# Will this change to a Trainium2 kernel pass its check?

The kernel runs 3 model parts in a row (siglip, confl, internlm) on the 8 cores of one Trainium2 chip. It is written with Tile and Bass and kept as a source tree under src/, which a build step joins into one file. The check builds it, runs it in the instruction-level simulator with the race detector on, and compares the outputs with a reference. The source before the change passes.

## The change

~~~diff
--- a/src/common/mlp.py
+++ b/src/common/mlp.py
@@ -8,6 +8,7 @@
     t.wait_ge(*loaded)
     for m, rows in enumerate(sizes):
         ps = a.f32((n + m) % 2, 256)
+        free(nc, s, (n + m) % 2)
         if n + m > 1:
             t.wait_ge(s.up_act, n + m - 1)
         for c in range(K):
@@ -18,7 +19,10 @@
         hooks.get(m, lambda: None)()
 def pieces(D):
     return [(u, lo, min(512, D - lo)) for u in range(2) for lo in range(0, D, 512)]
-def steps(nc, a, s, h, n, D, lhs, sizes, w, ready, loaded, dve=(), later=None):
+def free(nc, s, bank):
+    if bank in s.pieces:
+        nc.tensor.wait_ge(*s.pieces.pop(bank))
+def steps(nc, a, s, h, n, D, lhs, sizes, w, ready, loaded, dve=(), later=None, banks=(2, 3)):
     t, part, count = nc.tensor, a[f"part{h}"], len(pieces(D)) // 2
     def copied(q):
         mine = sum(p in dve for p in range(q))
@@ -26,12 +30,10 @@
     def step(q, u, lo, cols):
         if q == 0:
             t.wait_ge(*loaded)
-            t.wait_ge(s.dn_act, n[1])
-            t.wait_ge(s.dn_dve, n[2])
-        ps, on_dve = a.f32(2 + q % 2, cols), q in dve
-        if q > 1:
-            before = copied(q - 1)
-            t.wait_ge(*((s.dn_dve, before[1]) if q - 2 in dve else (s.dn_act, before[0])))
+        bank = banks[(n[0] + q) % len(banks)]
+        free(nc, s, bank)
+        ps, on_dve = a.f32(bank, cols), q in dve
+        s.pieces[bank] = (s.dn_dve, copied(q + 1)[1]) if on_dve else (s.dn_act, copied(q + 1)[0])
         for m, rows in enumerate(sizes):
             if q == 0 or (u == 1 and lo == 0):
                 t.wait_ge(*ready[m] if q == 0 else ready[-1])
--- a/src/common/sems.py
+++ b/src/common/sems.py
@@ -15,5 +15,6 @@
             setattr(self, n, [tc.alloc_semaphore(f"{n}{h}") for h in range(2)])
         for n in REMOTE:
             setattr(self, n, tc.alloc_semaphore(n, fresh=True))
+        self.pieces = {}
         self.gat, self.sct = (self.gat0, self.gat1), ((self.sct00, self.sct01), (self.sct10, self.sct11))
 
--- a/src/confl/attn.py
+++ b/src/confl/attn.py
@@ -19,5 +19,5 @@
     chain.collect(nc, a, s, 0, k0, 1.0, True)
 def project(nc, a, s, stream, h, outs, pieces):
     lhs = lambda m, u: a["mixT"][:, 0, h * 256 + u * 128 : h * 256 + u * 128 + 128]
-    return mlp.steps(nc, a, s, h, pieces, D, lhs, [128], a["cw_o"], [(s.at_x, outs + 2 * h + 2)], stream.at(plan.WO), (1, 3))
+    return mlp.steps(nc, a, s, h, pieces, D, lhs, [128], a["cw_o"], [(s.at_x, outs + 2 * h + 2)], stream.at(plan.WO), (1, 3), banks=(2, 3, 0, 1))
 
--- a/src/confl/conv.py
+++ b/src/confl/conv.py
@@ -56,11 +56,11 @@
         h = t // 2
         v.tensor_scalar(a["cn"][:, t, :], a.f32(CV[t], 128), tot[:, 0, t : t + 1], rs[:, t : t + 1], ALU.subtract, ALU.mult).then_inc(s.cv_dve, 1)
         nc.tensor.wait_ge(s.cv_dve, n + 1)
-        nc.tensor.transpose(a.b16(5 + h, 256)[:, (t % 2) * 128 : (t % 2) * 128 + 128], a["cn"][:, t, :], a["ident"][:, :]).then_inc(s.cv_tr, 1)
+        nc.tensor.transpose(a.b16(2 + h, 256)[:, (t % 2) * 128 : (t % 2) * 128 + 128], a["cn"][:, t, :], a["ident"][:, :]).then_inc(s.cv_tr, 1)
         if t % 2:
             nc.scalar.wait_ge(s.cv_tr, n + 1)
-            nc.scalar.activation(a["mixT"][:, 0, h * 256 : h * 256 + 256], a.b16(5 + h, 256), ACT.Silu, bias=vec("b_dw"), scale=vec("g_dw")).then_inc(s.cv_act, 1)
+            nc.scalar.activation(a["mixT"][:, 0, h * 256 : h * 256 + 256], a.b16(2 + h, 256), ACT.Silu, bias=vec("b_dw"), scale=vec("g_dw")).then_inc(s.cv_act, 1)
 def project(nc, a, s, stream, h, pieces, hooks):
     lhs = lambda m, u: a["mixT"][:, 0, h * 256 + u * 128 : h * 256 + u * 128 + 128]
-    mlp.down(mlp.steps(nc, a, s, h, pieces, D, lhs, [128], a["cw_pw2"], [(s.cv_act, 2 - h)], stream.at(plan.PW2), (1, 3)), hooks)
+    mlp.down(mlp.steps(nc, a, s, h, pieces, D, lhs, [128], a["cw_pw2"], [(s.cv_act, 2 - h)], stream.at(plan.PW2), (1, 3), banks=CV), hooks)
 
--- a/src/confl/qkv.py
+++ b/src/confl/qkv.py
@@ -1,5 +1,5 @@
 from concourse import mybir
-from src.common import tokens
+from src.common import mlp, tokens
 from src.common.exchange import ARRIVE
 from src.confl import plan
 from src.confl.config import K, SCALE
@@ -7,7 +7,7 @@
 ACT = mybir.ActivationFunctionType
 ACC, SWAP, VT = (0, 1, 4), (7, 2), 3
 ORDER = ((0, 1), (1, 0))
-def project(nc, a, s, stream, h, arrived, copies, vec, hooks={}):
+def project(nc, a, s, stream, h, arrived, vec, hooks={}):
     t, v, hall, w = nc.tensor, nc.vector, a[f"hall{h}"], a["cw_qkv"]
     cols = slice(h * 256, h * 256 + 256)
     t.wait_ge(s.gat[h], ARRIVE * arrived)
@@ -26,8 +26,8 @@
         else:
             nc.scalar.wait_ge(s.rot_pe, 6 * h + 3)
             nc.scalar.activation(a["vraw"][:, h, :], a.f32(ACC[2], 256), ACT.Identity, bias=vec("b_v")).then_inc(s.rot_act, 1)
-    t.wait_ge(s.dn_act, copies[0])
-    t.wait_ge(s.dn_dve, copies[1])
+    for b in (SWAP[1], VT):
+        mlp.free(nc, s, b)
     for i in ORDER[h]:
         t.wait_ge(s.rot_dve, 4 * h + i + 1)
         t.matmul(a.f32(SWAP[i], 256), a["swap"][:, :], (a["qraw"], a["kraw"])[i][:, cols], start=True, stop=True).then_inc(s.rot_pe, 1)
--- a/src/schedule.py
+++ b/src/schedule.py
@@ -1,6 +1,6 @@
 from concourse import mybir
 from src import prologue
-from src.common import outputs, own, plan, vectors
+from src.common import mlp, outputs, own, plan, vectors
 from src.common.arena import Arena
 from src.common.sems import Sems
 from src.common.stream import Stream
@@ -48,7 +48,7 @@
     tables.turn(nc, a, s)
     warm(nc, a, 3, 4)
     up1 = lambda h, hooks: ff.up(nc, a, s, stream, h, "f1", 10 + 4 * h, 3, C("b_f1up"), cplan.F1UP, hooks)
-    down1 = lambda h, hooks: ff.down(nc, a, s, stream, h, "f1", 10 + 4 * h, (24 + 4 * h, 16 + 4 * h, 8), cplan.F1DOWN, hooks)
+    down1 = lambda h, hooks: ff.down(nc, a, s, stream, h, "f1", 10 + 4 * h, (24 + 4 * h, 20 + 4 * h, 4), cplan.F1DOWN, hooks)
     up1(0, {2: lambda: take(1), 3: lambda: go(1, 1, 0)})
     down1(0, {0: lambda: out(1, 1)})
     nc.tensor.wait_ge(s.tab_dve, 3)
@@ -61,17 +61,17 @@
     own.seed(nc, a, s, 1, 2, 256)
     nc.tensor.wait_ge(s.kt_act, 2)
     warm(nc, a, 5, 4)
-    cqkv.project(nc, a, s, stream, 0, 4, (24, 8), C1, {0: lambda: got(1, 2, 0.5, True), 1: lambda: go(1, 2, 1)})
+    cqkv.project(nc, a, s, stream, 0, 4, C1, {0: lambda: got(1, 2, 0.5, True), 1: lambda: go(1, 2, 1)})
     out(1, 2)
     cqkv.rotate(nc, a, s, 0)
     warm(nc, a, 12, 5)
-    cqkv.project(nc, a, s, stream, 1, 4, (24, 8), C1)
+    cqkv.project(nc, a, s, stream, 1, 4, C1)
     table(nc, a, ACT.Exp, 2)
     cqkv.rotate(nc, a, s, 1)
     keep(1, 2)
     for h in range(2):
         outputs.send(nc, s, full[0], a[f"y0_{h}"][:, :], h, s.yout0)
-    attn.run(nc, a, s, stream, 8, 4, (32, 24, 8), 3)
+    attn.run(nc, a, s, stream, 8, 4, (32, 28, 4), 3)
     table(nc, a, ACT.Sigmoid, 3)
     go(0, 3, 2)
     out(0, 3)
@@ -82,8 +82,8 @@
     out(1, 3)
     key(2)
     keep(1, 3)
-    nc.tensor.wait_ge(s.dn_act, 28)
-    nc.tensor.wait_ge(s.dn_dve, 12)
+    for b in range(4):
+        mlp.free(nc, s, b)
     warm(nc, a, 5, 2)
     conv.glu(nc, a, s, stream, 0, 5, C1)
     warm(nc, a, 4, 2)
@@ -94,11 +94,12 @@
     iqkv.angles(nc, a)
     for c in (3, 4):
         keys.chunk(nc, a, s, stream, c, (2, 3))
+    for h in range(2):
+        own.seed(nc, a, s, h, 4, 256)
+    nc.tensor.wait_ge(s.kt_act, 10)
     conv.norm(nc, a, s, C1)
-    nc.tensor.wait_ge(s.kt_act, 10)
     for j, h in enumerate((1, 0)):
-        conv.project(nc, a, s, stream, h, (40 + 4 * j, 28 + 2 * j, 12 + 2 * j), {})
-        own.seed(nc, a, s, h, 4, 256)
+        conv.project(nc, a, s, stream, h, (40 + 4 * j, 32 + 2 * j, 8 + 2 * j), {})
     nc.tensor.wait_ge(s.cv_dve, 4)
     for h in (1, 0):
         got(h, 4, 1.0, True)
@@ -107,11 +108,9 @@
         for c in (5, 6) if h else ():
             key(c)
         keep(h, 4)
-    nc.tensor.wait_ge(s.dn_act, 32)
-    nc.tensor.wait_ge(s.dn_dve, 16)
     warm(nc, a, 5, 2)
     up2 = lambda j, h, hooks: ff.up(nc, a, s, stream, h, "f2", 18 + 4 * j, 6, C("b_f2up"), cplan.F2UP, hooks)
-    down2 = lambda j, h, hooks, later=None: ff.down(nc, a, s, stream, h, "f2", 18 + 4 * j, (48 + 4 * j, 32 + 4 * j, 16), cplan.F2DOWN, hooks, later)
+    down2 = lambda j, h, hooks, later=None: ff.down(nc, a, s, stream, h, "f2", 18 + 4 * j, (48 + 4 * j, 36 + 4 * j, 12), cplan.F2DOWN, hooks, later)
     for t in range(2):
         iqkv.fold(nc, a, s, stream, C(f"ilm_g{t}"), t)
     up2(0, 1, {})
--- a/src/siglip/attn.py
+++ b/src/siglip/attn.py
@@ -16,5 +16,5 @@
 def project(nc, a, s, stream, h):
     lhs = lambda m, u: a["mixT"][:, m, h * 256 + u * 128 : h * 256 + u * 128 + 128]
     ready = [(s.at_x, 2 * h + 1), (s.at_x, 2 * h + 2)]
-    return mlp.steps(nc, a, s, h, (6 * h, 2 * h, 4 * h), D, lhs, [128, 128], a["sw_o"], ready, stream.at(plan.WO), (1, 2, 4, 5))
+    return mlp.steps(nc, a, s, h, (6 * h, 4 * h, 2 * h), D, lhs, [128, 128], a["sw_o"], ready, stream.at(plan.WO), (1, 4), banks=(2, 3, 0, 1))
 
--- a/src/siglip/ff.py
+++ b/src/siglip/ff.py
@@ -11,5 +11,5 @@
     lhs = lambda m, u: a[f"hid{h}"][0 : FF[m], m, u * 128 : u * 128 + 128]
     ready = [(s.up_act, 5 * h + m + 1) for m in range(5)]
     nc.tensor.wait_ge(*stream.at(plan.DOWN_T))
-    mlp.down(mlp.steps(nc, a, s, h, (12 + 6 * h, 4 + 6 * h, 8), D, lhs, FF, a["sw_down"], ready, stream.at(plan.DOWN)), hooks)
+    mlp.down(mlp.steps(nc, a, s, h, (12 + 6 * h, 8 + 6 * h, 4), D, lhs, FF, a["sw_down"], ready, stream.at(plan.DOWN)), hooks)
 
~~~

## Review

The change replaces fixed counts on dn_act and dn_dve with a table s.pieces that holds, per PSUM bank, the last copy to wait for. This read is to show how src/common/mlp.py fills and waits on banks before the change, and which counts each piece increments.

~~~text
$ cat -n src/common/mlp.py | sed -n '1,75p'
1	from concourse import mybir
2	from src.common import exchange, tokens
3	from src.common.exchange import ARRIVE
4	ACT = mybir.ActivationFunctionType
5	def up(nc, a, s, h, n, K, w, sizes, func, bias, arrived, loaded, hooks):
6	    t, hall, hid = nc.tensor, a[f"hall{h}"], a[f"hid{h}"]
7	    t.wait_ge(s.gat[h], ARRIVE * arrived)
8	    t.wait_ge(*loaded)
9	    for m, rows in enumerate(sizes):
10	        ps = a.f32((n + m) % 2, 256)
11	        if n + m > 1:
12	            t.wait_ge(s.up_act, n + m - 1)
13	        for c in range(K):
14	            i = t.matmul(ps[0:rows, :], w(c, m), tokens.half(hall, c), start=c == 0, stop=c == K - 1)
15	        i.then_inc(s.up_pe, 1)
16	        nc.scalar.wait_ge(s.up_pe, n + m + 1)
17	        nc.scalar.activation(hid[0:rows, m, :], ps[0:rows, :], func, bias=bias(m)[0:rows, 0:1]).then_inc(s.up_act, 1)
18	        hooks.get(m, lambda: None)()
19	def pieces(D):
20	    return [(u, lo, min(512, D - lo)) for u in range(2) for lo in range(0, D, 512)]
21	def steps(nc, a, s, h, n, D, lhs, sizes, w, ready, loaded, dve=(), later=None):
22	    t, part, count = nc.tensor, a[f"part{h}"], len(pieces(D)) // 2
23	    def copied(q):
24	        mine = sum(p in dve for p in range(q))
25	        return n[1] + q - mine, n[2] + mine
26	    def step(q, u, lo, cols):
27	        if q == 0:
28	            t.wait_ge(*loaded)
29	            t.wait_ge(s.dn_act, n[1])
30	            t.wait_ge(s.dn_dve, n[2])
31	        ps, on_dve = a.f32(2 + q % 2, cols), q in dve
32	        if q > 1:
33	            before = copied(q - 1)
34	            t.wait_ge(*((s.dn_dve, before[1]) if q - 2 in dve else (s.dn_act, before[0])))
35	        for m, rows in enumerate(sizes):
36	            if q == 0 or (u == 1 and lo == 0):
37	                t.wait_ge(*ready[m] if q == 0 else ready[-1])
38	            i = t.matmul(ps, lhs(m, u), w[0:rows, m, lo : lo + cols], start=m == 0, stop=m == len(sizes) - 1)
39	        i.then_inc(s.dn_pe, 1)
40	        eng = nc.vector if on_dve else nc.scalar
41	        eng.wait_ge(s.dn_pe, n[0] + q + 1)
42	        out = part[:, u, lo : lo + cols]
43	        (eng.tensor_copy(out, ps) if on_dve else eng.copy(out, ps)).then_inc(s.dn_dve if on_dve else s.dn_act, 1)
44	        if q % count == count - 1:
45	            send = lambda: scatter(nc, a, s, h, u, D, copied(q + 1))
46	            send() if later is None else later.append(send)
47	    return [lambda q=q, p=p: step(q, *p) for q, p in enumerate(pieces(D))]
48	def down(todo, hooks):
49	    for q, step in enumerate(todo):
50	        step()
51	        hooks.get(q, lambda: None)()
52	def scatter(nc, a, s, h, u, D, copies):
53	    nc.gpsimd.wait_ge(s.dn_act, copies[0])
54	    nc.gpsimd.wait_ge(s.dn_dve, copies[1])
55	    exchange.scatter(nc, s, a[f"recv{h}"][:, u : u + 1, 0:D], a[f"part{h}"][:, u : u + 1, 0:D], s.sct[h][u])
~~~

Before the change, lines 29 to 34 of src/common/mlp.py order banks 2 and 3 by the copies, and line 5 up uses banks 0 and 1 with up_act only. This read is to show the order in src/schedule.py: which calls stand between the pieces and which dn counts each call passes.

~~~text
$ cat -n src/schedule.py | sed -n '1,78p'
1	from concourse import mybir
2	from src import prologue
3	from src.common import outputs, own, plan, vectors
4	from src.common.arena import Arena
5	from src.common.sems import Sems
6	from src.common.stream import Stream
7	from src.common.warm import table, warm
8	from src.confl import attn, chain, conv, ff, tables
9	from src.confl import plan as cplan
10	from src.confl import qkv as cqkv
11	from src.internlm import keys, mix, scores, spread
12	from src.internlm import qkv as iqkv
13	from src.siglip import attn as sattn
14	from src.siglip import chain as schain
15	from src.siglip import ff as sff
16	from src.siglip import start
17	ACT = mybir.ActivationFunctionType
18	BF = mybir.dt.bfloat16
19	def blocks(nc, a, s, stream, ins, pid, vs, vc, vt, full):
20	    S, C = (lambda n: a["vecS"][:, vs.col[n] :]), (lambda n: a["vecC"][:, vc.col[n] :])
21	    C1 = lambda n: C(n)[:, 0:1]
22	    key = lambda c: keys.chunk(nc, a, s, stream, c, (4, 7))
23	    got = lambda h, k, factor, seeded=False: chain.collect(nc, a, s, h, k, factor, seeded)
24	    take = lambda h: chain.handover(nc, a, s, h, 1, 288)
25	    go = lambda h, k, n: chain.settle(nc, a, s, h, k, n)
26	    out = lambda h, k: own.launch(nc, a, s, h, k, 256)
27	    keep = lambda h, k: own.save(nc, a, s, h, k, 256)
28	    sattn.run(nc, a, s, stream)
29	    table(nc, a, ACT.Gelu_apprx_tanh, 0)
30	    warm(nc, a, 5, 4)
31	    schain.settle(nc, a, s, 0)
32	    own.launch(nc, a, s, 0, 0, 288)
33	    schain.collect(nc, a, s, 1)
34	    warm(nc, a, 4, 4)
35	    schain.settle(nc, a, s, 1)
36	    own.launch(nc, a, s, 1, 0, 288)
37	    warm(nc, a, 7, 4)
38	    up_bias = a["vecS"][:, vs.col["b_up"] : vs.col["b_up"] + 4], S("b_up_t")
39	    sff.up(nc, a, s, stream, 0, up_bias, {})
40	    cplan.load_gated(nc, a, s, ins, pid)
41	    tables.loaded(nc, s, stream)
42	    tables.expand(nc, a, s, stream, a["taps"])
43	    cqkv.clear(nc, a, s)
44	    sff.down(nc, a, s, stream, 0, {})
45	    sff.up(nc, a, s, stream, 1, up_bias, {3: lambda: take(0), 4: lambda: go(0, 1, 0)})
46	    sff.down(nc, a, s, stream, 1, {1: lambda: out(0, 1)})
47	    table(nc, a, ACT.Silu, 1)
48	    tables.turn(nc, a, s)
49	    warm(nc, a, 3, 4)
50	    up1 = lambda h, hooks: ff.up(nc, a, s, stream, h, "f1", 10 + 4 * h, 3, C("b_f1up"), cplan.F1UP, hooks)
51	    down1 = lambda h, hooks: ff.down(nc, a, s, stream, h, "f1", 10 + 4 * h, (24 + 4 * h, 16 + 4 * h, 8), cplan.F1DOWN, hooks)
52	    up1(0, {2: lambda: take(1), 3: lambda: go(1, 1, 0)})
53	    down1(0, {0: lambda: out(1, 1)})
54	    nc.tensor.wait_ge(s.tab_dve, 3)
55	    key(0)
56	    nc.tensor.wait_ge(s.up_act, 14)
57	    warm(nc, a, 4, 0)
58	    up1(1, {2: lambda: got(0, 2, 0.5), 3: lambda: go(0, 2, 1)})
59	    own.launch(nc, a, s, 0, 2, 256, False)
60	    down1(1, {})
61	    own.seed(nc, a, s, 1, 2, 256)
62	    nc.tensor.wait_ge(s.kt_act, 2)
63	    warm(nc, a, 5, 4)
64	    cqkv.project(nc, a, s, stream, 0, 4, (24, 8), C1, {0: lambda: got(1, 2, 0.5, True), 1: lambda: go(1, 2, 1)})
65	    out(1, 2)
66	    cqkv.rotate(nc, a, s, 0)
67	    warm(nc, a, 12, 5)
68	    cqkv.project(nc, a, s, stream, 1, 4, (24, 8), C1)
69	    table(nc, a, ACT.Exp, 2)
70	    cqkv.rotate(nc, a, s, 1)
71	    keep(1, 2)
72	    for h in range(2):
73	        outputs.send(nc, s, full[0], a[f"y0_{h}"][:, :], h, s.yout0)
74	    attn.run(nc, a, s, stream, 8, 4, (32, 24, 8), 3)
75	    table(nc, a, ACT.Sigmoid, 3)
76	    go(0, 3, 2)
77	    out(0, 3)
78	    key(1)
~~~

For lines 78 to 150 of src/schedule.py: which calls stand between the pieces, and which dn counts and bank numbers does each call pass?

~~~text
$ cat -n src/schedule.py | sed -n '78,150p'
78	    key(1)
79	    keep(0, 3)
80	    got(1, 3, 1.0, True)
81	    go(1, 3, 2)
82	    out(1, 3)
83	    key(2)
84	    keep(1, 3)
85	    nc.tensor.wait_ge(s.dn_act, 28)
86	    nc.tensor.wait_ge(s.dn_dve, 12)
87	    warm(nc, a, 5, 2)
88	    conv.glu(nc, a, s, stream, 0, 5, C1)
89	    warm(nc, a, 4, 2)
90	    conv.glu(nc, a, s, stream, 1, 5, C1)
91	    table(nc, a, ACT.Silu, 4)
92	    nc.tensor.wait_ge(s.kt_act, 6)
93	    conv.taps(nc, a, s)
94	    iqkv.angles(nc, a)
95	    for c in (3, 4):
96	        keys.chunk(nc, a, s, stream, c, (2, 3))
97	    conv.norm(nc, a, s, C1)
98	    nc.tensor.wait_ge(s.kt_act, 10)
99	    for j, h in enumerate((1, 0)):
100	        conv.project(nc, a, s, stream, h, (40 + 4 * j, 28 + 2 * j, 12 + 2 * j), {})
101	        own.seed(nc, a, s, h, 4, 256)
102	    nc.tensor.wait_ge(s.cv_dve, 4)
103	    for h in (1, 0):
104	        got(h, 4, 1.0, True)
105	        go(h, 4, 3)
106	        out(h, 4)
107	        for c in (5, 6) if h else ():
108	            key(c)
109	        keep(h, 4)
110	    nc.tensor.wait_ge(s.dn_act, 32)
111	    nc.tensor.wait_ge(s.dn_dve, 16)
112	    warm(nc, a, 5, 2)
113	    up2 = lambda j, h, hooks: ff.up(nc, a, s, stream, h, "f2", 18 + 4 * j, 6, C("b_f2up"), cplan.F2UP, hooks)
114	    down2 = lambda j, h, hooks, later=None: ff.down(nc, a, s, stream, h, "f2", 18 + 4 * j, (48 + 4 * j, 32 + 4 * j, 16), cplan.F2DOWN, hooks, later)
115	    for t in range(2):
116	        iqkv.fold(nc, a, s, stream, C(f"ilm_g{t}"), t)
117	    up2(0, 1, {})
118	    down2(0, 1, {})
119	    own.seed(nc, a, s, 1, 5, 256)
120	    up2(1, 0, {3: lambda: got(1, 5, 0.5, True)})
121	    def last_norm():
122	        own.average(nc, a, s, 1, 5)
123	        chain.final(nc, a, s, 1, 5)
124	        spread.square(nc, a, s)
125	    def last_spread():
126	        spread.average(nc, a, s, 13)
127	        spread.normalize(nc, a, s)
128	    rest = []
129	    down2(1, 0, {0: last_norm, 2: last_spread}, rest)
130	    spread.launch(nc, a, s)
131	    nc.gpsimd.wait_ge(s.gat[1], 112)
132	    for send in rest:
133	        send()
134	    key(7)
135	    warm(nc, a, 20, 0)
136	def tail(nc, a, s, full):
137	    outputs.send(nc, s, full[2], a["y1_1"][:, :], 0, s.yout1)
138	    table(nc, a, ACT.Exp, 5)
139	    iqkv.project(nc, a, s, 7)
140	    iqkv.rotate(nc, a, s)
141	    scores.cached(nc, a, s, lambda: (own.seed(nc, a, s, 0, 5, 256), own.total(nc, a, s, 0, 5, 256)))
142	    scores.softmax(nc, a, s, lambda: own.add(nc, a, s, 0, 5, 256, 0.5))
143	    own.rows(nc, a, s, 0, own.place(a, 0, 5, 256))
144	    nc.sync.wait_ge(s.yout0, 16 * 8)
145	    nc.sync.wait_ge(s.il_pe, 8)
146	    nc.sync.nop().then_inc(s.fin, 1)
147	    nc.scalar.wait_ge(s.yout1, 16 * 4)
148	    nc.scalar.nop().then_inc(s.fin1, 1)
149	    own.average(nc, a, s, 0, 5)
150	    chain.final(nc, a, s, 0, 5)
~~~

src/schedule.py showed the order and the counts passed. src/confl/conv.py moves its transposes to banks 2 and 3 and its projections to the banks of CV. This read is to show CV, the readers of the CV banks in norm, and the waits around them.

~~~text
$ cat -n src/confl/conv.py | sed -n '1,66p'
1	from concourse import mybir
2	from src.common import exchange, mlp, tokens
3	from src.common.exchange import ARRIVE
4	from src.common.rsqrt import rsqrt
5	from src.confl import plan
6	from src.confl.config import D, EPS, K, TAPS
7	ALU = mybir.AluOpType
8	ACT = mybir.ActivationFunctionType
9	AX = mybir.AxisListType
10	GLU = ((0, 1), (2, 3))
11	CV = (4, 7, 0, 1)
12	def glu(nc, a, s, stream, h, arrived, vec):
13	    t, hall, w = nc.tensor, a[f"hall{h}"], a["cw_pw1"]
14	    t.wait_ge(s.gat[h], ARRIVE * arrived)
15	    t.wait_ge(s.pw_in, 32)
16	    for i in (1, 0):
17	        for c in range(K):
18	            x = t.matmul(a.f32(GLU[h][i], 256), w[:, i, c, :], tokens.half(hall, c), start=c == 0, stop=c == K - 1)
19	        x.then_inc(s.glu_pe, 1)
20	    nc.scalar.wait_ge(s.glu_pe, 2 * h + 1)
21	    nc.scalar.activation(a["sig"][:, h, :], a.f32(GLU[h][1], 256), ACT.Sigmoid, bias=vec("b_gate")).then_inc(s.glu_act, 1)
22	    nc.vector.wait_ge(s.glu_act, h + 1)
23	    nc.vector.wait_ge(s.glu_pe, 2 * h + 2)
24	    nc.vector.scalar_tensor_tensor(a["uT"][:, 7 + 256 * h : 263 + 256 * h], a.f32(GLU[h][0], 256), vec("b_u"), a["sig"][:, h, :], ALU.add, ALU.mult).then_inc(s.glu_dve, 1)
25	def taps(nc, a, s):
26	    p, v = nc.tensor, nc.vector
27	    for t in range(4):
28	        p.wait_ge(s.glu_dve, 2 if t else 1)
29	        for j in range(TAPS):
30	            x = p.matmul(a.f32(CV[t], 128), a["uT"][:, t * 128 + j : t * 128 + j + 128], a["diag"][:, j, :], start=j == 0, stop=j == TAPS - 1)
31	        x.then_inc(s.cv_pe, 1)
32	        v.wait_ge(s.cv_pe, t + 1)
33	        v.bn_stats(a["cst"][:, t, :], a.f32(CV[t], 128))
34	        v.drain()
35	        v.bn_aggr(a["cmv"][:, t, :], a["cst"][:, t, :])
36	    mv, sq = a["cmv"], a["csq"][:, 0, :]
37	    v.drain()
38	    v.tensor_tensor(sq, mv[:, :, 0], mv[:, :, 0], ALU.mult)
39	    v.drain()
40	    v.tensor_tensor(mv[:, :, 1], mv[:, :, 1], sq, ALU.add).then_inc(s.cst_dve, 1)
41	    nc.gpsimd.wait_ge(s.cst_dve, 1)
42	    exchange.gather(nc, s, a["cstall"][:, :, :], mv[:, :, :].rearrange("p t z -> p (t z)"), s.conv)
43	def norm(nc, a, s, vec):
44	    v, tot, sq = nc.vector, a["ctot"], a["csq"][:, 0, :]
45	    v.wait_ge(s.conv, ARRIVE)
46	    v.tensor_reduce(tot[:, :, :], a["cstall"][:, :, :].rearrange("p r (t z) -> p z t r", z=2), AX.X, ALU.add)
47	    v.drain()
48	    v.tensor_scalar(tot[:, :, :], tot[:, :, :], 0.125, None, ALU.mult)
49	    v.drain()
50	    v.tensor_tensor(sq, tot[:, 0, :], tot[:, 0, :], ALU.mult)
51	    v.drain()
52	    v.scalar_tensor_tensor(tot[:, 1, :], sq, EPS, tot[:, 1, :], ALU.subtract, ALU.subtract)
53	    rs = rsqrt(v, tot[:, 1, :], a["csq"])
54	    v.drain()
55	    for n, t in enumerate((2, 3, 0, 1)):
56	        h = t // 2
57	        v.tensor_scalar(a["cn"][:, t, :], a.f32(CV[t], 128), tot[:, 0, t : t + 1], rs[:, t : t + 1], ALU.subtract, ALU.mult).then_inc(s.cv_dve, 1)
58	        nc.tensor.wait_ge(s.cv_dve, n + 1)
59	        nc.tensor.transpose(a.b16(5 + h, 256)[:, (t % 2) * 128 : (t % 2) * 128 + 128], a["cn"][:, t, :], a["ident"][:, :]).then_inc(s.cv_tr, 1)
60	        if t % 2:
61	            nc.scalar.wait_ge(s.cv_tr, n + 1)
62	            nc.scalar.activation(a["mixT"][:, 0, h * 256 : h * 256 + 256], a.b16(5 + h, 256), ACT.Silu, bias=vec("b_dw"), scale=vec("g_dw")).then_inc(s.cv_act, 1)
63	def project(nc, a, s, stream, h, pieces, hooks):
64	    lhs = lambda m, u: a["mixT"][:, 0, h * 256 + u * 128 : h * 256 + u * 128 + 128]
65	    mlp.down(mlp.steps(nc, a, s, h, pieces, D, lhs, [128], a["cw_pw2"], [(s.cv_act, 2 - h)], stream.at(plan.PW2), (1, 3)), hooks)
~~~

CV is banks 4, 7, 0 and 1, so conv.project now fills banks 4 and 7, which schedule.py line 22 also gives to key. Open hazard: key(5) and key(6) at line 108 follow project without mlp.free. What does src/internlm/keys.py wait for before writing its banks?

~~~text
$ cat -n src/internlm/keys.py | sed -n '1,40p'
1	from src.internlm import plan
2	GROUP = 8
3	def chunk(nc, a, s, stream, c, banks):
4	    t, out = nc.tensor, a["kTc"][:, plan.KB * c : plan.KB * c + plan.KB, :]
5	    raw, turned = out.rearrange("p b e -> p (b e)"), out.rearrange("p b (q r) -> p b q r", q=plan.KQ)
6	    t.wait_ge(*stream.at(plan.KEY[c]))
7	    for i in range(2):
8	        ps, n = a.b16(banks[i]), 2 * c + i
9	        if n > 1:
10	            t.wait_ge(s.kt_act, n - 1)
11	        for r in range(GROUP):
12	            lo = (GROUP * i + r) * 128
13	            x = t.transpose(ps[:, r * 128 : r * 128 + 128], raw[:, lo : lo + 128], a["ident"][:, :])
14	        x.then_inc(s.kt_pe, 1)
15	    nc.scalar.wait_ge(s.kt_pe, 2 * c + 2)
16	    for i in range(2):
17	        src = a.b16(banks[i]).rearrange("p (r b q) -> p b q r", r=GROUP, b=plan.KB)
18	        nc.scalar.copy(turned[:, :, :, GROUP * i : GROUP * i + GROUP], src).then_inc(s.kt_act, 1)
~~~

Between project and key(5) stand the tensor wait on cv_dve 4 and the calls got, go and out for half 1. Does src/common/own.py make the tensor engine wait for DVE or Activation work that stands behind the last copies of half 0?

~~~text
$ cat -n src/common/own.py | sed -n '1,80p'
1	from concourse import mybir
2	from src.common import exchange
3	from src.common.exchange import ARRIVE
4	from src.common.rsqrt import rsqrt1
5	ALU = mybir.AluOpType
6	BANK = 5
7	BIAS = (0, 1, 4, 5, 6, 7)
8	DIRECT = ((3, 4), (2, 3, 4, 5))
9	HALVED = (2, 5)
10	def place(a, h, k, W):
11	    return a.f32(BANK + h, W) if k in DIRECT[h] else a["xown"][:, h, 0:W]
12	def ones(a, h, k):
13	    return (a["selh"], a["selgh"]) if k in DIRECT[h] and k in HALVED else (a["sel"], a["selg"])
14	def stat(a, h):
15	    return a.bank[BANK + h][:, 500:502]
16	def epsilon(nc, a, h, k, first):
17	    return nc.tensor.matmul(stat(a, h), a["ones1"][:, :], a["eps"][:, int(k > 0), :], start=first, stop=False, skip_group_check=True)
18	def seed(nc, a, s, h, k, W):
19	    t, ps, direct = nc.tensor, a.f32(BANK + h, W), k in DIRECT[h]
20	    t.wait_ge(s.own_dve[h], 2 * k + 2)
21	    t.wait_ge(s.own_act[h], sum(j < k for j in DIRECT[h]))
22	    if direct:
23	        t.matmul(ps, a["ident32"][:, :], a["xown"][:, h, 0:W], start=True, stop=False, skip_group_check=True)
24	    epsilon(nc, a, h, k, not direct)
25	    t.matmul(ps, ones(a, h, k)[1][:, :], a["brow"][:, BIAS[k], 0:W], start=False, stop=False, skip_group_check=True)
26	def total(nc, a, s, h, k, W):
27	    t, ps, recv, sel = nc.tensor, a.f32(BANK + h, W), a[f"recv{h}"], ones(a, h, k)[0]
28	    for u in range(2):
29	        t.wait_ge(s.sct[h][u], ARRIVE * (k + 1))
30	        for g in range(4):
31	            i = t.matmul(ps[32 * g : 32 * g + 32, :], sel[:, u, :], recv[:, u, g * W : g * W + W], start=False, stop=u == 1, skip_group_check=True)
32	    i.then_inc(s.own_pe[h], 1)
33	def add(nc, a, s, h, k, W, factor):
34	    v, x = nc.vector, a["xown"][:, h, 0:W]
35	    v.drain()
36	    v.wait_ge(s.own_pe[h], 2 * k + 2)
37	    if k not in DIRECT[h]:
38	        v.scalar_tensor_tensor(x, a.f32(BANK + h, W), factor, x, ALU.mult, ALU.add)
39	        v.drain()
40	def update(nc, a, s, h, k, W, factor=1.0):
41	    add(nc, a, s, h, k, W, factor)
42	    rows(nc, a, s, h, place(a, h, k, W))
43	def rows(nc, a, s, h, x):
44	    v, st, mv = nc.vector, a["st"][:, h, :], a["mv"][:, h, :]
45	    v.bn_stats(st, x)
46	    v.drain()
47	    v.bn_aggr(mv, st)
48	    v.drain()
49	    v.scalar_tensor_tensor(mv[:, 1:2], mv[:, 0:1], mv[:, 0:1], mv[:, 1:2], ALU.mult, ALU.add).then_inc(s.own_dve[h], 1)
50	def average(nc, a, s, h, k):
51	    nc.tensor.wait_ge(s.own_dve[h], 2 * k + 3)
52	    nc.tensor.matmul(stat(a, h), a["gsum"][:, :], a["mv"][:, h, :], start=False, stop=True, skip_group_check=True).then_inc(s.own_pe[h], 1)
53	def moments(nc, a, s, h, k):
54	    v, ps, tot = nc.vector, stat(a, h), a["tot"][:, h, :]
55	    v.wait_ge(s.own_pe[h], 2 * k + 3)
56	    v.tensor_scalar(tot[:, 2:3], ps[:, 0:1], ps[:, 0:1], ps[:, 1:2], ALU.mult, ALU.subtract)
57	    return ps[:, 0:1], rsqrt1(v, tot[:, 2:3], a["nw"][:, h, :])
58	def normalize(nc, a, s, h, k, W, gain, bias):
59	    v, xn, tmp = nc.vector, a[f"xn{h}"][:, 0:W], a[f"tmp{h}"][:, 0:W]
60	    mean, r = moments(nc, a, s, h, k)
61	    v.scalar_tensor_tensor(tmp, place(a, h, k, W), mean, gain, ALU.subtract, ALU.mult)
62	    v.drain()
63	    v.scalar_tensor_tensor(xn, tmp, r, bias, ALU.mult, ALU.add)
64	    turn(nc, a, s, h, W)
65	def turn(nc, a, s, h, W):
66	    v, xn, K = nc.vector, a[f"xn{h}"][:, 0:W], W // 32
67	    v.drain()
68	    v.transpose(a[f"hsend{h}"][:, 0:W].rearrange("p (c t) -> p c t", c=K), xn.rearrange("p (q c) -> p c q", c=K)).then_inc(s.own_dve[h], 1)
69	def save(nc, a, s, h, k, W):
70	    nc.scalar.wait_ge(s.own_dve[h], 2 * k + 4)
71	    nc.scalar.copy(a["xown"][:, h, 0:W], place(a, h, k, W)).then_inc(s.own_act[h], 1)
72	def launch(nc, a, s, h, k, W, hold=True):
73	    nc.gpsimd.wait_ge(s.own_dve[h], 2 * k + 4)
74	    exchange.gather(nc, s, a[f"hall{h}"][:, :, 0:W], a[f"hsend{h}"][:, 0:W], s.gat[h])
75	    if hold:
76	        nc.gpsimd.wait_ge(s.gat[h], ARRIVE * (k + 2))
~~~

src/confl/chain.py holds collect and settle: which waits does the tensor engine make there, and on whose increments?

~~~text
$ cat -n src/confl/chain.py | sed -n '1,70p'
1	from src.common import own
2	from src.confl.config import W
3	MOVES = ((0, 0, 256, 0, 0), (1, 0, 32, 0, 256), (1, 32, 224, 1, 0), (2, 0, 64, 1, 224), (2, 64, 192, 2, 0), (3, 0, 96, 2, 192), (3, 96, 160, 3, 0))
4	def collect(nc, a, s, h, k, factor, seeded=False):
5	    seeded or own.seed(nc, a, s, h, k, W)
6	    own.total(nc, a, s, h, k, W)
7	    own.update(nc, a, s, h, k, W, factor)
8	def handover(nc, a, s, h, k, Ws):
9	    v, t, x, y, ps = nc.vector, nc.tensor, a["xown"][:, h, :], a[f"y0_{h}"], a.f32(own.BANK + h, Ws)
10	    own.seed(nc, a, s, h, k, Ws)
11	    own.total(nc, a, s, h, k, Ws)
12	    v.drain()
13	    v.wait_ge(s.own_pe[h], 2 * k + 2)
14	    v.tensor_tensor(y[:, :], ps, x[:, 0:Ws], own.ALU.add).then_inc(s.y_dve, 1)
15	    t.wait_ge(s.y_dve, h + 1)
16	    for g, lo, n, src, first in MOVES:
17	        t.matmul(ps[32 * g : 32 * g + 32, lo : lo + n], a["ident"][:, 32 * src : 32 * src + 32], y[:, first : first + n], start=True, stop=True, skip_group_check=True)
18	    own.epsilon(nc, a, h, k, False).then_inc(s.hand_pe, 1)
19	    v.wait_ge(s.hand_pe, h + 1)
20	    v.tensor_copy(x[:, 0:W], ps[:, 0:W])
21	    v.drain()
22	    own.rows(nc, a, s, h, x[:, 0:W])
23	def norm(a, n):
24	    return a["normL"][:, 2 * n, :], a["normL"][:, 2 * n + 1, :]
25	def settle(nc, a, s, h, k, n):
26	    own.average(nc, a, s, h, k)
27	    own.normalize(nc, a, s, h, k, W, *norm(a, n))
28	def final(nc, a, s, h, k):
29	    v, x, tmp, (gain, bias) = nc.vector, own.place(a, h, k, W), a[f"tmp{h}"][:, 0:W], norm(a, 4)
30	    mean, r = own.moments(nc, a, s, h, k)
31	    v.scalar_tensor_tensor(tmp, x, mean, gain, own.ALU.subtract, own.ALU.mult)
32	    v.drain()
33	    v.scalar_tensor_tensor(a[f"y1_{h}"][:, :], tmp, r, bias, own.ALU.mult, own.ALU.add).then_inc(s.y_dve, 1)
~~~

In chunk the tensor engine waits only for stream.at and kt_act, and settle makes it wait for own_dve, so bank 4's copy by Activation with dn_act 35 has no wait so far; bank 7's DVE copy stands before own.rows. From which engine is the load behind stream.at(plan.KEY) issued?

~~~text
$ grep -rnE 'KEY|kTc|def at|def run|def load|dma_start|\.queue|nc\.(sync|scalar|gpsimd|tensor)\.(dma|nop)' src
src/schedule.py:146:    nc.sync.nop().then_inc(s.fin, 1)
src/schedule.py:148:    nc.scalar.nop().then_inc(s.fin1, 1)
src/schedule.py:151:def run(tc, ins, outs):
src/schedule.py:178:        nc.scalar.nop().then_inc(s.fin3, 1)
src/schedule.py:182:        nc.gpsimd.nop().then_inc(s.fin2, 1)
src/schedule.py:185:    nc.sync.dma_start(out=outs[2][:, :], in_=a["y2all"][:, :, :].rearrange("p q w -> p (q w)"))
src/internlm/plan.py:1:KEY = range(40, 48)
src/internlm/plan.py:14:        stream.load(nc.sync, KEY[c], a["kTc"][:, KB * c : KB * c + KB, :].rearrange("p b e -> p (b e)"), src[c, :, :])
src/internlm/scores.py:17:        x = t.matmul(out[:, b, :], a["kTc"][:, b, :], a["qI"][:, b, :], start=b == 0, stop=b == B - 1, skip_group_check=True)
src/internlm/keys.py:4:    t, out = nc.tensor, a["kTc"][:, plan.KB * c : plan.KB * c + plan.KB, :]
src/internlm/keys.py:6:    t.wait_ge(*stream.at(plan.KEY[c]))
src/common/outputs.py:12:    eng.dma_start(out=view(out), in_=view(full))
src/common/stream.py:5:    def at(self, key):
src/common/stream.py:8:    def load(self, eng, key, out, in_):
src/common/stream.py:13:        eng.dma_start(out=out, in_=in_).then_inc(self.ring[i % RING], 16)
src/common/plan.py:54:    yield chain(175584, SLAB, ("kTc", BF, 128, 128, 128))
src/common/vectors.py:14:def load(eng, vec, row, sem, part=slice(None)):
src/common/vectors.py:16:        eng.dma_start(out=row[:, lo : lo + n], in_=ap.rearrange("(r n) -> r n", r=1)).then_inc(sem, 16)
src/common/vectors.py:32:        eng.dma_start(out=out[32 * g : 32 * g + 32, :], in_=row.broadcast_to([32, W])).then_inc(sem, 16)
src/common/attention.py:61:def run(nc, a, s, n, q, k, v, mix, bias, dh, rows, idle, between):
src/confl/tables.py:32:def loaded(nc, s, stream):
src/confl/attn.py:4:def run(nc, a, s, stream, n, outs, pieces, k0):
src/confl/plan.py:19:def load(nc, a, stream, ins):
src/confl/plan.py:28:def load_rows(nc, a, stream, ins):
src/confl/plan.py:33:def load_gated(nc, a, s, ins, pid):
src/confl/plan.py:36:        nc.scalar.dma_start(out=a["cw_pw1"][:, i, :, :], in_=src).then_inc(s.pw_in, 16)
src/confl/plan.py:40:            nc.scalar.dma_start(out=rows[2 * i + j, :], in_=ins["confl_" + ("g_", "b_")[j] + n]).then_inc(s.row_in, 16)
src/confl/plan.py:45:        nc.sync.dma_start(out=a["normL"][32 * g : 32 * g + 32, :, :], in_=src).then_inc(s.norm_in2, 16)
src/confl/plan.py:46:def load_last(nc, a, stream, ins, which):
src/build.py:158:def load(name):
src/siglip/chain.py:4:def loaded(nc, s, stream):
src/siglip/start.py:5:def run(nc, a, s, stream, cols, finish, small):
src/siglip/attn.py:4:def run(nc, a, s, stream):
src/siglip/plan.py:15:def load(nc, a, stream, ins):
src/siglip/plan.py:19:def load_rows(nc, a, stream, ins):
src/siglip/plan.py:22:def load_norm(nc, a, s, ins):
src/siglip/plan.py:25:def load_rest(nc, a, s, stream, ins):
src/siglip/entry.py:5:def load(nc, a, s, ins, pid):
src/siglip/entry.py:8:        nc.scalar.dma_start(out=a["x64"][16 * t : 16 * t + 16, :], in_=src).then_inc(s.res_in[t // 2], 16)
~~~

Line 14 of src/internlm/plan.py loads the key chunks on nc.sync. Which waits stand on nc.sync, and where are the key chunks loaded?

~~~text
$ grep -rnE 'sync\.wait_ge|keys\(|eng\.wait_ge|\.keys\b|load_last\(|load_rest\(' src
src/prologue.py:35:    nc.sync.wait_ge(s.gat[1], ARRIVE)
src/prologue.py:36:    splan.load_rest(nc, a, s, stream, ins)
src/prologue.py:40:    wait = lambda sem, n: nc.sync.wait_ge(sem, ARRIVE * n)
src/prologue.py:41:    nc.sync.wait_ge(s.vec_pe, 4)
src/prologue.py:43:    iplan.keys(nc, a, stream, ins, range(1))
src/prologue.py:45:    iplan.keys(nc, a, stream, ins, range(1, 4))
src/prologue.py:49:    iplan.keys(nc, a, stream, ins, range(4, 6))
src/prologue.py:52:    iplan.keys(nc, a, stream, ins, range(6, 7))
src/prologue.py:55:    cplan.load_last(nc, a, stream, ins, cplan.F2UP)
src/prologue.py:57:    cplan.load_last(nc, a, stream, ins, cplan.F2DOWN)
src/prologue.py:60:    iplan.keys(nc, a, stream, ins, range(7, 8))
src/prologue.py:78:        eng.wait_ge(s.vec_dve, 3)
src/schedule.py:144:    nc.sync.wait_ge(s.yout0, 16 * 8)
src/schedule.py:145:    nc.sync.wait_ge(s.il_pe, 8)
src/internlm/mix.py:29:        eng.wait_ge(s.il_pe, 11 + n)
src/internlm/plan.py:11:def keys(nc, a, stream, ins, chunks):
src/common/stream.py:12:            eng.wait_ge(self.ring[i % RING], 16 * (i // RING))
src/common/mlp.py:41:        eng.wait_ge(s.dn_pe, n[0] + q + 1)
src/common/attention.py:29:        eng.wait_ge(s.at_p, n + i)
src/common/attention.py:31:        eng.wait_ge(s.at_r, n + i + 1)
src/common/attention.py:33:        eng.wait_ge(s.at_t, n + i - 2)
src/confl/plan.py:42:    nc.sync.wait_ge(s.row_in, 160)
src/confl/plan.py:46:def load_last(nc, a, stream, ins, which):
src/build.py:68:        self.imports = list(dict.fromkeys([m for m, _, _ in self.names.values()] + list(self.modules.values())))
src/siglip/start.py:24:        qkv.keys(nc, a, s, h)
src/siglip/plan.py:25:def load_rest(nc, a, s, stream, ins):
src/siglip/plan.py:28:    nc.sync.wait_ge(s.zero, 1)
src/siglip/qkv.py:36:def keys(nc, a, s, h):
src/siglip/qkv.py:51:        eng.wait_ge(s.zero, 2)
src/siglip/qkv.py:66:    eng.wait_ge(s.gat[h], ARRIVE)
src/siglip/qkv.py:79:        eng.wait_ge(s.v_pe, u + 1)
~~~

Key chunks 4 and 5 load from src/prologue.py line 49. Which waits stand ahead on nc.sync: could one need an arrival that only follows the copies of half 0?

~~~text
$ cat -n src/prologue.py | sed -n '33,80p'
33	    splan.load_norm(nc, a, s, ins)
34	def weights(nc, a, s, stream, ins, rows):
35	    nc.sync.wait_ge(s.gat[1], ARRIVE)
36	    splan.load_rest(nc, a, s, stream, ins)
37	    cplan.load(nc, a, stream, ins)
38	    cplan.norms(nc, a, s, rows)
39	def later(nc, a, s, stream, ins):
40	    wait = lambda sem, n: nc.sync.wait_ge(sem, ARRIVE * n)
41	    nc.sync.wait_ge(s.vec_pe, 4)
42	    wait(s.gat[1], 2)
43	    iplan.keys(nc, a, stream, ins, range(1))
44	    wait(s.sct[0][1], 2)
45	    iplan.keys(nc, a, stream, ins, range(1, 4))
46	    wait(s.sct[1][1], 2)
47	    iplan.values(nc, a, stream, ins, 0, 2)
48	    wait(s.sct[0][1], 3)
49	    iplan.keys(nc, a, stream, ins, range(4, 6))
50	    wait(s.sct[1][1], 3)
51	    iplan.values(nc, a, stream, ins, 2, 3)
52	    iplan.keys(nc, a, stream, ins, range(6, 7))
53	    wait(s.gat[1], 4)
54	    iplan.values(nc, a, stream, ins, 4, 6)
55	    cplan.load_last(nc, a, stream, ins, cplan.F2UP)
56	    wait(s.sct[1][1], 4)
57	    cplan.load_last(nc, a, stream, ins, cplan.F2DOWN)
58	    wait(s.gat[1], 5)
59	    iplan.weights(nc, a, stream, ins, range(1))
60	    iplan.keys(nc, a, stream, ins, range(7, 8))
61	    wait(s.conv, 1)
62	    iplan.weights(nc, a, stream, ins, range(1, 3))
63	    wait(s.sct[1][1], 5)
64	    iplan.last(nc, a, stream, ins)
65	    wait(s.sct[1][1], 6)
66	    iplan.values(nc, a, stream, ins, 3, 4)
67	    iplan.values(nc, a, stream, ins, 6, 8)
68	def columns(nc, a, s, vs, vt, vc):
69	    ps = a.f32(7, vs.w)
70	    nc.tensor.wait_ge(s.col_dve, 1)
71	    vectors.columns(nc, a, vs, a["rowS"], ps, (s.vec_in1, 16 * (len(vs.loads) - splan.FIRST)), s.vec_pe, slice(18, None))
72	    vectors.keep(nc, ps, a["vecS"][:, 0 : vs.w], (s.vec_pe, 2), s.vec_dve)
73	    for i, (vec, row, sem, out) in enumerate(((vt, "rowT", s.vec_in3, "taps"), (vc, "rowC", s.vec_in2, "vecC"))):
74	        ps = a.f32((2, 4)[i], vec.w)
75	        vectors.columns(nc, a, vec, a[row], ps, (sem, 16 * len(vec.loads)), s.vec_pe)
76	        vectors.keep(nc, ps, a[out][:, 0 : vec.w], (s.vec_pe, 3 + i), s.vec_dve)
77	    for eng in (nc.scalar, nc.vector, nc.tensor):
78	        eng.wait_ge(s.vec_dve, 3)
~~~

src/prologue.py lines 48 and 49 let chunk 5 load after sct[0][1] reaches ARRIVE * 3, long before conv, so that wait orders no conv copy of half 0. Banks 2, 3 and 7 have ordering waits on the lines read; bank 4 against key(5) has none.

## Verdict

1. The change replaces fixed dn_act and dn_dve waits with s.pieces, a per-bank wait taken by mlp.free in up, steps, cqkv.project and schedule.py. The new counts fit the split: siglip attention 8 and 4, then 20 and 4, 28 and 4, 32 and 8, 36 and 12.
2. Norm transposes in banks 2 and 3: the kt_act 10 wait now precedes them; project waits cv_act 1 and 2 before later users. Closed.
3. Earlier seeds in banks 5 and 6: seed waits own_dve and own_act; norm has left those banks. Closed for ordering; the effect of the start flags was not followed.
4. conv.project now fills CV, banks 4, 7, 0 and 1. The last project's piece 0 fills bank 4; Activation copies it with dn_act 35. Nothing frees banks 4 and 7 before key(5), which writes both. keys.chunk waits its load (prologue.py 48 and 49, early) and old kt_act counts. total waits sct[1], average waits own_dve[1]; DVE's copy of bank 7 precedes own.rows, so bank 7 is ordered. Bank 4 is not: on dn_act, piece 2 waits for 34, not 35. Formerly pieces used banks 2 and 3.
5. Weighs most: key(5) overwrites bank 4 unordered with Activation's read. Likely reported as a race.

Forecast: data race.

## The check

~~~text
tile_stack_siglip_confl_internlm.py: 41 modules, 1517 lines
E   concourse.bass_interp.WorkerRaceCondition: Worker process crashed during simulation: 1 (exit code 1), 2 (exit code 1), 3 (exit code 1), 4 (exit code 1), 5 (exit code 1), 6 (exit code 1), 7 (exit code 1), 8 (exit code 1)
E   Worker 1 raised bass_rust.PsumBankConflict: PSUM bank conflict (core 0): PE WRITE(bank4) and the earlier Activation READ(bank4) both use PSUM bank 4, partitions 0-31, and nothing orders them: the earlier instruction is Activation instruction #154 and engine PE is only synchronized with Activation instructions through #153. Two engines may not access one 2048-byte PSUM bank within the same 32-partition quadrant at the same time, reads included and whether or not their bytes overlap (here partitions 0-127 on Activation and 0-127 on PE): the bank is one single-ported RAM per partition and the hardware does not arbitrate. On trn2 the NEFF runs to completion and NRT reports TRAINIUM_NC_ERROR_TYPE_PSUM_COLLISION (NRT_EXEC_COMPLETED_WITH_ERR, code 1004), a colliding read can return corrupted data and a colliding Activation or DVE write is mostly dropped; measured for every pairing of a PE write, an Activation read or write and a DVE read or write in one block, clean across quadrants and across banks. Order the two with a semaphore wait, or put them on different banks. (neuron-cc's sched
E   Prior Instruction I-2693 : ACT TensorCopy wait:S[dn_pe]>=45 out=[dt.bfloat16@timed_kernel/part0_132_set:[[2304, 128], [1, 512]]] in=[dt.float32@bank4_set:[[512, 128], [1, 512]]]  update:S[dn_act]++1 layer=timed_kernel
E   Current Instruction I-2753 :  PE Matmult wait:S[kt_act]>=9 out=[dt.bfloat16@bank4_set:[[1024, 128], [1, 128]]] in=[dt.bfloat16@timed_kernel/ident_94_set:[[128, 128], [1, 128]], dt.bfloat16@timed_kernel/kTc_203_set+10240:[[16384, 128], [1, 128]]] start_tensor_calc=True stop_tensor_calc=True is_transpose=True tile_size=(128, 128) tile_position=(0, 0)  layer=timed_kernel
E   Prior READ AP: PhysicalAccessPattern(ap=[[512, 128], [1, 512]], offset=0, dtype=dt.float32, dynamic_ap_info=None, memref='bank4', memsetref='bank4_set', shape_register=None, bass_ap=None)
E   Current WRITE AP: PhysicalAccessPattern(ap=[[1024, 128], [1, 128]], offset=0, dtype=dt.bfloat16, dynamic_ap_info=None, memref='bank4', memsetref='bank4_set', shape_register=None, bass_ap=None)
E   Prior Instruction Traceback:
E     File "test_sim_stack_siglip_confl_internlm.py", line 1161, in test_tile_stack_siglip_confl_internlm
E       _rtest()
E     File "test_sim_stack_siglip_confl_internlm.py", line 867, in test_tile_stack_siglip_confl_internlm
E       _ret = tile_stack_siglip_confl_internlm_kernel(tc, ins, outs)
E     File "src/main.py:6, in tile_stack_siglip_confl_internlm_kernel
E       schedule__run(tc, ins, outs)
E     File "src/schedule.py:168, in schedule__run
E       schedule__blocks(nc, a, s, stream, ins, pid, vs, vc, vt, full)
E     File "src/schedule.py:102, in schedule__blocks
E       confl_conv__project(nc, a, s, stream, h, (40 + 4 * j, 32 + 2 * j, 8 + 2 * j), {})
E     File "src/confl/conv.py:65, in confl_conv__project
E       common_mlp__down(common_mlp__steps(nc, a, s, h, pieces, confl_config__D, lhs, [128], a["cw_pw2"], [(s.cv_act, 2 - h)], stream.at(confl_plan__PW2), (1, 3), banks=confl_conv__CV), hooks)
E     File "src/common/mlp.py:52, in common_mlp__down
E       step()
E     File "src/common/mlp.py:49, in <lambda>
E       return [lambda q=q, p=p: step(q, *p) for q, p in enumerate(common_mlp__pieces(D))]
E     File "src/common/mlp.py:45, in step
E       (eng.tensor_copy(out, ps) if on_dve else eng.copy(out, ps)).then_inc(s.dn_dve if on_dve else s.dn_act, 1)
E   Current Instruction Traceback:
E     File "test_sim_stack_siglip_confl_internlm.py", line 1161, in test_tile_stack_siglip_confl_internlm
E       _rtest()
E     File "test_sim_stack_siglip_confl_internlm.py", line 867, in test_tile_stack_siglip_confl_internlm
E       _ret = tile_stack_siglip_confl_internlm_kernel(tc, ins, outs)
E     File "src/main.py:6, in tile_stack_siglip_confl_internlm_kernel
E       schedule__run(tc, ins, outs)
E     File "src/schedule.py:168, in schedule__run
E       schedule__blocks(nc, a, s, stream, ins, pid, vs, vc, vt, full)
E     File "src/schedule.py:109, in schedule__blocks
E       key(c)
E     File "src/schedule.py:22, in <lambda>
E       key = lambda c: internlm_keys__chunk(nc, a, s, stream, c, (4, 7))
E     File "src/internlm/keys.py:13, in internlm_keys__chunk
E       x = t.transpose(ps[:, r * 128 : r * 128 + 128], raw[:, lo : lo + 128], a["ident"][:, :])
E   (The other workers' errors are in this exception's `raised`, and on stderr.)
1 failed
~~~

## Finding the cause

The check stopped with PsumBankConflict on bank 4, as expected: Activation's copy, waiting on dn_pe 45, against the transpose of key, waiting on kt_act 9. The patch makes keys.chunk take the pending wait of each bank. Does the race go, and does any other report follow it?

The message names a PE write to bank 4 from keys.chunk, with kt_act 9 as its wait, against Activation's copy of bank 4 into part0, which waits for dn_pe 45. That copy is piece 0 of the second conv.project (half 0, first count 44), and it raises dn_act to 35. The change passes banks=CV in src/confl/conv.py, so the pieces fill banks 4, 7, 0 and 1 and not 2 and 3. The waits are recorded in s.pieces, but keys.chunk, which key(5) calls with banks 4 and 7 at schedule.py line 109, never calls mlp.free. PE had waited for Activation's copy 34 of bank 0, not 35. DVE's copy of bank 7 precedes own.rows, whose own_dve PE awaits.

~~~diff
--- a/src/internlm/keys.py
+++ b/src/internlm/keys.py
@@ -1,3 +1,4 @@
+from src.common import mlp
 from src.internlm import plan
 GROUP = 8
 def chunk(nc, a, s, stream, c, banks):
@@ -6,6 +7,7 @@
     t.wait_ge(*stream.at(plan.KEY[c]))
     for i in range(2):
         ps, n = a.b16(banks[i]), 2 * c + i
+        mlp.free(nc, s, banks[i])
         if n > 1:
             t.wait_ge(s.kt_act, n - 1)
         for r in range(GROUP):
~~~

The bank 4 conflict should go, because key(5) then waits for dn_act 35 before bank 4 and dn_dve 11 before bank 7. Both increments come from copies issued earlier, so no new cycle of waits is expected. The kernel likely passes; the effect of the start flags of the earlier seeds was not followed and is the remaining doubt.

~~~text
tile_stack_siglip_confl_internlm.py: 41 modules, 1519 lines
Relative error of output 0 in the simulator: 3.650e-03
Relative error of output 1 in the simulator: 4.978e-03
Relative error of output 2 in the simulator: 6.475e-03
1 passed
~~~

The fix was run again with one part left out at a time (lines of the changed kernel):
- src/internlm/keys.py:1: needed; without it: E   NameError: name 'mlp' is not defined
- src/internlm/keys.py:9: needed; without it: E   concourse.bass_interp.WorkerRaceCondition: Worker process crashed during simulation: 1 (exit code 1), 2 (exit code 1), 3 (exit code 1), 4 (exit code 1), 5 (exit code 1), 6 (exit code 1), 7 (exit c

## Why

In src/confl/conv.py the change passes banks=CV, so conv.project fills banks 4, 7, 0 and 1. The copy of piece 0 of half 0, on Activation, reads bank 4 and raises dn_act to 35. The wait for it is recorded in s.pieces, but keys.chunk did not call mlp.free, and key(5) wrote bank 4 after waiting for kt_act 9. The check reported PsumBankConflict between that copy and that write. With mlp.free in keys.chunk the kernel passed; without that line a WorkerRaceCondition came back, its text cut before any bank. The line serves banks 4 and 7 alike, so the runs do not isolate bank 7.

For bank 4, recording the copy's wait in s.pieces failed while key(5) did not take it and held once it did; before the change, conv pieces used banks 2 and 3, not key(5)'s 4 and 7.

Read before the verdict: src/common/mlp.py:1-75, src/schedule.py:1-78, src/schedule.py:78-150, src/confl/conv.py:1-66, src/internlm/keys.py:1-40, src/common/own.py:1-80, src/confl/chain.py:1-70, src/prologue.py:33-80.
